# Will this change to a Trainium2 kernel pass its check?

The kernel runs 3 model parts in a row (gte, moonl, ernie) on the 8 cores of one Trainium2 chip. It is written with Tile and Bass and kept as a source tree under src/, which a build step joins into one file. The check builds it, runs it in the instruction-level simulator with the race detector on, and compares the outputs with a reference. The source before the change passes.

## The change

~~~diff
--- a/src/common/mlp.py
+++ b/src/common/mlp.py
@@ -7,17 +7,17 @@
     return k.bank.f32(b, len(cfg.GROUPS[g]) * SLOTS * cfg.TOK)
 def out(k, cfg, slot):
     return k.bank.f32(cfg.DOWN + slot, cfg.KT * cfg.TOK)
-def up_steps(k, cfg, xp, wg, wu, g, g0):
+def up_steps(k, cfg, xp, wg, wu, g, g0, a=0, b=SLOTS):
     pe, s = k.nc.tensor, k.s
     if g >= 2:
         pe.wait_ge(s.hd, g0 + g - 1)
-    for w, b, sem in ((wg, g % 2, s.gt), (wu, 2 + g % 2, s.up)):
+    for w, ps, sem in ((wg, g % 2, s.gt), (wu, 2 + g % 2, s.up)):
         for j, f in enumerate(cfg.GROUPS[g]):
             first = cfg.TILES[f]
-            dst = bank(k, cfg, b, j).rearrange("p (s n) -> p s n", s=SLOTS)
+            dst = bank(k, cfg, ps, j).rearrange("p (s n) -> p s n", s=SLOTS)[:, a:b]
             for t in range(cfg.KT):
-                last = pe.matmul(dst, w[:, t, first : first + 128], xp[:, :, t, :], start=t == 0, stop=t == cfg.KT - 1)
-                if t == cfg.KT - 1 and f == cfg.GROUPS[g][-1]:
+                last = pe.matmul(dst, w[:, t, first : first + 128], xp[:, a:b, t, :], start=t == 0, stop=t == cfg.KT - 1)
+                if t == cfg.KT - 1 and f == cfg.GROUPS[g][-1] and b == SLOTS:
                     last.then_inc(sem, 1)
                 yield
 def up_act(k, cfg, buf, g, g0):
--- a/src/common/sems.py
+++ b/src/common/sems.py
@@ -8,7 +8,7 @@
     "mtd", "op", "gt", "up", "ga", "hd", "dn", "pt", "su",
     "ro", "mt8", "mtp", "mtc", "lt", "la", "lx", "lz", "ltt", "rk", "rq", "qx", "lp", "kn", "ke", "qo_d", "qo_a", "ko", "rx", "y1", "y3",
     "fw", "fv", "fe", "fx", "fh", "fg", "fa", "fd", "fp", "fs", "mz",
-    "kp", "kev_a", "kev_d", "ep", "er", "em", "ew", "en", "er3", "ex", "eh", "ed", "ef", "ey",
+    "kp", "kev_a", "kev_d", "ep", "er", "em", "ew", "en", "ex", "eh", "ed", "ef", "ey",
     "rwp", "rw", "rwa",
     "hi", "xa", "xx1", "xs1", "xps", "xp1_1", "xp1_2", "xp1_3", "l0", "xk", "xl", "xn", "xr", "xm", "xx2", "xp2_1", "xp2_2", "xp2_3", "l1", "xmF", "xf1", "xp3_1", "xp3_2", "xp3_3", "xo", "xh", "x2A", "xf", "sent",
     "s_mix", "s_x1", "s_part", "s_lat", "s_mmix", "s_h2", "s_mpart", "s_f2",
--- a/src/ernie/attn.py
+++ b/src/ernie/attn.py
@@ -1,5 +1,6 @@
 from src.common.isa import ACT, ALU, AX, spread
 from src.common.stream import landed
+from src.moonl import mlp
 from src.ernie.config import COLS, LESS, MAXIMA, MIXED, NEW_LESS, NK, SCALE, SCORES, SEQ, SPLIT, SUMS
 PARTS = ((6, 0, SPLIT), (7, SPLIT, NK - SPLIT))
 def bank(k, part):
@@ -37,7 +38,7 @@
         for t in range(NK):
             last = pe.matmul(k.bank.f32(6, COLS)[:, 8 * j : 8 * j + 8], e.vc[:, j, t, :], e.pT[:, t, 8 * j : 8 * j + 8], start=t == 0, stop=t == NK - 1)
     last.then_inc(s.ep, 1)
-    k.fill.to(96)
+    k.fill.to(mlp.UP)
 def act(k):
     act, e, s = k.nc.scalar, k.e, k.s
     for part, (_, first, n) in enumerate(PARTS):
--- a/src/ernie/config.py
+++ b/src/ernie/config.py
@@ -4,5 +4,5 @@
 SPLIT = 6
 FT = 3
 SCALE = 0.088388348
-PROJ, SWAP, SCORES, MAXIMA, LESS, NEW_LESS, SUMS, MIXED, OUT, ROWS, TURNED, GATE, UP, DOWN, TOTAL = 1, 2, (3, 4), 5, (6, 7), 8, 9, 10, 11, 12, 13, 14, 15, 16, 17
+PROJ, SWAP, SCORES, MAXIMA, LESS, NEW_LESS, SUMS, MIXED, OUT, GATE, UP, DOWN, TOTAL = 1, 2, (3, 4), 5, (6, 7), 8, 9, 10, 11, 12, 13, 14, 15
 
--- a/src/ernie/mlp.py
+++ b/src/ernie/mlp.py
@@ -1,18 +1,21 @@
 from src.common import exchange, warm
-from src.common.exchange import FIRST_GOT
+from src.common.exchange import FIRST_GOT, GOT
 from src.common.isa import ACT, ALU
+from src.common.norms import EH2
 from src.common.stream import landed
 from src.ernie.config import DOWN, FT, GATE, TOTAL, UP
 def pe(k):
     pe, e, s = k.nc.tensor, k.e, k.s
     for name in ("ewg", "ewu", "ewd"):
         landed(k, pe, name)
-    pe.wait_ge(s.er3, 2)
+    pe.wait_ge(s.no, EH2)
+    pe.wait_ge(s.xh, GOT)
+    tokens = e.h2A[:].rearrange("p r (t n) -> p t n r", t=8)
     for w, bank in ((e.ewg, 4), (e.ewu, 5)):
-        out = k.bank.f32(bank, 72).rearrange("p (f n) -> p f n", f=FT)
+        out = k.bank.f32(bank, 72).rearrange("p (f n r) -> p f n r", f=FT, n=3)
         for f in range(FT):
             for t in range(8):
-                last = pe.matmul(out[:, f], w[:, t, f * 128 : f * 128 + 128], e.h2A[:, t, :], start=t == 0, stop=t == 7)
+                last = pe.matmul(out[:, f], w[:, t, f * 128 : f * 128 + 128], tokens[:, t], start=t == 0, stop=t == 7)
         last.then_inc(s.ep, 1)
 def pe_down(k):
     pe, e, s = k.nc.tensor, k.e, k.s
--- a/src/ernie/oproj.py
+++ b/src/ernie/oproj.py
@@ -4,7 +4,7 @@
 from src.common.isa import ACT, ALU, cast, spread
 from src.common.norms import EH2, act_rstd
 from src.common.stream import landed
-from src.ernie.config import OUT, ROWS, TURNED
+from src.ernie.config import OUT
 def out(k):
     return k.bank.f32(7, 48).rearrange("p (t n) -> p t n", t=8)
 def pe(k):
@@ -21,15 +21,7 @@
         last = pe.matmul(k.bank.f32(5, 3), k.c.ones[:], e.esq2[:, t, :], start=t == 0, stop=t == 7)
     last.then_inc(s.ns, 1)
     k.fill(24)
-    pe.wait_ge(s.no, EH2)
-    for t in range(8):
-        last = pe.transpose(k.bank.bf(4, 1024, rows=(0, 3))[:, t * 128 : t * 128 + 128], e.eh2[:, t, :], k.c.id[:])
-    last.then_inc(s.ep, 1)
     k.fill.rest()
-    pe.wait_ge(s.xh, GOT)
-    for t in range(8):
-        last = pe.transpose(k.bank.bf(6, 192)[:, 24 * t : 24 * t + 24], e.h2R[:, t * 128 : t * 128 + 128], k.c.id[:24, :24])
-    last.then_inc(s.ep, 1)
 def act(k):
     act, e, s = k.nc.scalar, k.e, k.s
     act.wait_ge(s.ex, 3)
@@ -50,20 +42,12 @@
     dve.wait_ge(s.ng, 8)
     dve.wait_ge(s.nr, 8)
     dve.tensor_tensor(e.eh2[:], e.exg2[:], spread(e.ers2[:], 1, 8), op=ALU.mult).then_inc(s.no, 1)
-def dve_rows(k):
-    dve, e, s = k.nc.vector, k.e, k.s
-    dve.wait_ge(s.ep, ROWS)
-    dve.tensor_copy(e.hrow[:], k.bank.bf(4, 1024, rows=(0, 3))).then_inc(s.er3, 1)
-def dve_all(k):
-    dve, e, s = k.nc.vector, k.e, k.s
-    dve.wait_ge(s.ep, TURNED)
-    dve.tensor_copy(e.h2A[:].rearrange("p t n -> p (t n)"), k.bank.bf(6, 192)).then_inc(s.er3, 1)
 def pool(k):
     pool, e, s = k.nc.gpsimd, k.e, k.s
     flat = lambda t: t[:].rearrange("p t n -> p (t n)")
     pool.wait_ge(s.ex, 1)
     exchange.to_partner(k, e.xoR[:], e.xoS[:], s.xo, s.sent)
-    pool.wait_ge(s.er3, 1)
-    exchange.to_all(k, e.h2R[:], e.hrow[:], s.xh, s.sent, "repeat", "R i n -> S (i R) n")
+    pool.wait_ge(s.no, EH2)
+    exchange.to_all(k, e.h2A[:], flat(e.eh2), s.xh, s.sent, "repeat", "R p f -> S p R f")
     exchange.to_first(k, [e.x2A[:, r, :] for r in range(8)], flat(e.ex2), s.x2A)
 
--- a/src/ernie/plan.py
+++ b/src/ernie/plan.py
@@ -2,19 +2,19 @@
 from src.common.isa import BF, F32, P
 from src.moonl import plan as moonl
 LATER = moonl.KEEP["latA"][0]
-KEEP = {**stack(LATER, LATER + 2 * KB, ("h2R", (24, 1024), BF)), **stack(LATER + 2 * KB, LATER + 5 * KB, ("parts", (P, 8, 192), BF)), **stack(LATER + 5 * KB, LATER + 6 * KB, ("x2A", (P, 8, 24), F32))}
+KEEP = {**stack(LATER, LATER + 2 * KB, ("h2A", (P, 8, 24), BF)), **stack(LATER + 2 * KB, LATER + 5 * KB, ("parts", (P, 8, 192), BF)), **stack(LATER + 5 * KB, LATER + 6 * KB, ("x2A", (P, 8, 24), F32))}
 KEYS = stack(W0, W1, ("kc", (P, 6, 11, 128), BF))
 QUERIES = stack(W0, W0 + 22 * KB, ("ewq", (P, 8, 1024), BF), ("ewu", (P, 8, 384), BF))
 GATE = stack(W0 + 22 * KB, W1, ("ewg", (P, 8, 384), BF))
 CACHE = stack(W3, W3 + 34 * KB, ("kT", (P, 66, 128), BF), ("vc", (P, 6, 11, 128), BF))
-SMALL = stack(W2 + 22 * KB, W3, ("ewk", (P, 8, 128), BF), ("ewv", (P, 8, 128), BF), ("ewd", (P, 3, 1024), BF), ("hrow", (3, 1024), BF))
+SMALL = stack(W2 + 22 * KB, W3, ("ewk", (P, 8, 128), BF), ("ewv", (P, 8, 128), BF), ("ewd", (P, 3, 1024), BF))
 OUT = stack(W3 + 34 * KB, END, ("ewo", (P, 8, 1024), BF))
 PARTNER = stack(moonl.BASE, moonl.ACT["x2"][0], ("x6", (P, 2, 8, 3), BF), ("xoR", (P, 8, 3), F32))
 ACTS = stack(
     moonl.FIRST_END, LAST,
     ("esq", (P, 2, 8, 3), BF), ("exg", (P, 2, 8, 3), F32), ("ers", (P, 6), F32), ("eh6", (P, 2, 8, 3), BF), ("qk", (P, 10, 6), F32), ("et", (P, 9, 6), F32), ("eq6", (P, 9, 6), BF),
     ("m1", (P, 48), F32), ("m2", (P, 48), F32), ("m3", (48, 1), F32), ("dg", (48, 48), BF), ("pT", (P, 11, 48), BF), ("pn", (P, 48), F32), ("pvn", (P, 48), F32), ("tot", (P, 48), F32),
-    ("emix", (P, 48), BF), ("xoS", (P, 8, 3), F32), ("ex2", (P, 8, 3), F32), ("esq2", (P, 8, 3), BF), ("exg2", (P, 8, 3), F32), ("ers2", (P, 3), F32), ("eh2", (P, 8, 3), BF), ("h2A", (P, 8, 24), BF),
+    ("emix", (P, 48), BF), ("xoS", (P, 8, 3), F32), ("ex2", (P, 8, 3), F32), ("esq2", (P, 8, 3), BF), ("exg2", (P, 8, 3), F32), ("ers2", (P, 3), F32), ("eh2", (P, 8, 3), BF),
     ("eact", (P, 72), F32), ("ehid", (P, 3, 24), BF), ("epart", (P, 192), BF), ("yT", (P, 8, 24), BF),
 )
 ROWS = stack(moonl.ACT["mhid"][0], moonl.ACT["mpart"][0], ("erows", (24, 1024), BF))
--- a/src/ernie/qkv.py
+++ b/src/ernie/qkv.py
@@ -15,7 +15,7 @@
     for t in range(8):
         last = pe.matmul(k.bank.f32(7, 6).rearrange("p (s n) -> p s n", s=2), k.c.ones[:], e.esq[:, :, t, :], start=t == 0, stop=t == 7)
     last.then_inc(s.ns, 1)
-    k.fill(6)
+    k.fill(8)
     for name in ("ewk", "ewv", "ewq"):
         landed(k, pe, name)
     pe.wait_ge(s.no, EH6)
@@ -26,7 +26,7 @@
             last = pe.matmul(ps[:, j], w[:, t, first : first + 128], e.eh6[:, :, t, :], start=t == 0, stop=t == 7)
             k.fill.beat(t, 4)
     last.then_inc(s.ep, 1)
-    k.fill(3)
+    k.fill(6)
     pe.wait_ge(s.er, 1)
     pe.matmul(k.bank.f32(5, 54), k.c.swap_f[:], e.qk[:, 0:9].rearrange("p j n -> p (j n)"), start=True, stop=True).then_inc(s.ep, 1)
     k.fill(2)
--- a/src/moonl/first.py
+++ b/src/moonl/first.py
@@ -7,6 +7,7 @@
 from src.ernie import keys
 from src.gte import side
 from src.moonl.config import CFG, FIRST, HIDDEN
+from src.moonl import mlp
 from src.moonl.inp import x
 SLOT = (1, 0, 2, 3)
 OWN = SLOT.index(0)
@@ -75,7 +76,7 @@
     last.then_inc(s.fd, 1)
     side.pe_mean(k)
     side.pe_squares(k)
-    k.fill(12)
+    k.fill.to(mlp.OWN)
     side.pe_rows(k)
 def act(k):
     act, m, s = k.nc.scalar, k.m, k.s
--- a/src/moonl/mlp.py
+++ b/src/moonl/mlp.py
@@ -3,12 +3,16 @@
 from src.common.isa import ALU
 from src.moonl.config import CFG
 G0, D0, P0, U0 = 4, 5, 4, 6
+OWN, UP = 64, 160
 def steps(k):
     pe, m, s = k.nc.tensor, k.m, k.s
     pe.wait_ge(s.no, norms.H2)
+    for g in range(2):
+        yield from mlp.up_steps(k, CFG, m.h2[:], m.mwg, m.mwu, g, G0, 0, 1)
     pe.wait_ge(s.xx2, 3 * GOT)
-    for g in range(len(CFG.GROUPS)):
-        yield from mlp.up_steps(k, CFG, m.h2[:], m.mwg, m.mwu, g, G0)
+    for g in range(2):
+        yield from mlp.up_steps(k, CFG, m.h2[:], m.mwg, m.mwu, g, G0, 1)
+    yield from mlp.up_steps(k, CFG, m.h2[:], m.mwg, m.mwu, 2, G0)
     yield from mlp.down_steps(k, CFG, m.mhid, m.mwd, G0)
 def act_up(k, groups, back=True):
     k.nc.scalar.preload_act_table(CFG.FUNC)
--- a/src/schedule.py
+++ b/src/schedule.py
@@ -39,9 +39,9 @@
     items += [gate(s.s_x1, 3 * SENT)] + out_w + gate_up[:3]
     items += [gate(s.s_part, 3 * SENT), gate(s.gt, 4)] + gate_up[3:] + keys[:3]
     items += [gate(s.s_lat, 4 * SENT), gate(s.up, 4)] + keys[3:] + [gate(s.mz, 1)] + down_w + e_loads.key_value_w(k)
-    items += [gate(s.vp, 4)] + values[:3] + [gate(s.s_mmix, SENT), gate(s.fh, 1)] + e_keys.gates(gate, s, 8) + queries[:2]
-    items += e_keys.gates(gate, s, len(e_keys.GROUPS)) + queries[2:]
-    last = [gate(s.s_h2, 3 * SENT), gate(s.s_f2, 4 * SENT)] + values[3:] + e_loads.out_w(k)
+    items += [gate(s.vp, 4)] + values[:3]
+    last = [gate(s.s_mmix, SENT), gate(s.fh, 1)] + e_keys.gates(gate, s, 8) + queries[:2]
+    last += e_keys.gates(gate, s, len(e_keys.GROUPS)) + queries[2:] + [gate(s.s_h2, 3 * SENT), gate(s.s_f2, 4 * SENT)] + values[3:] + e_loads.out_w(k)
     return items, last + e_loads.gate_w(k) + e_loads.up_w(k) + e_loads.down_w(k)
 def sp(k):
     nc, s = k.nc, k.s
@@ -178,9 +178,7 @@
     e_attn.dve_mix(k)
     m_mlp.dve_up(k, (1, 2))
     e_oproj.dve(k)
-    e_oproj.dve_rows(k)
     m_mlp.dve_own(k)
-    e_oproj.dve_all(k)
     m_mlp.dve_sum(k)
     m_mlp.dve_last(k)
     e_mlp.dve(k)
~~~

## Review

The change moves Ernie's h2A tile, drops the er3 semaphore, splits the up_steps matmuls and moves some loads, in the same order, from items to last. In what order do the engine streams and the load queues run in the first 80 lines of src/schedule.py?

~~~text
$ cat -n src/schedule.py | sed -n '1,80p'
1	from types import SimpleNamespace
2	from src.common import arena, attention, consts, params, sems, stream
3	from src.common import exchange, fill, warm
4	from src.common.exchange import FIRST_GOT, SENT
5	from src.ernie import attn as e_attn
6	from src.ernie import keys as e_keys
7	from src.ernie import loads as e_loads
8	from src.ernie import mlp as e_mlp
9	from src.ernie import oproj as e_oproj
10	from src.ernie import plan as e_plan
11	from src.ernie import qkv as e_qkv
12	from src.gte import attn as g_attn
13	from src.gte import loads as g_loads
14	from src.gte import mlp as g_mlp
15	from src.gte import oproj as g_oproj
16	from src.gte import plan as g_plan
17	from src.gte import qkv as g_qkv
18	from src.gte import rows as g_rows
19	from src.gte import side as g_side
20	from src.gte import turn as g_turn
21	from src.moonl import ahead as m_ahead
22	from src.moonl import attn as m_attn
23	from src.moonl import first as m_first
24	from src.moonl import inp as m_inp
25	from src.moonl import lift as m_lift
26	from src.moonl import loads as m_loads
27	from src.moonl import mlp as m_mlp
28	from src.moonl import oproj as m_oproj
29	from src.moonl import plan as m_plan
30	from src.moonl import proj as m_proj
31	from src.moonl import reorder as m_reorder
32	from src.moonl import rows as m_rows
33	def loads(k):
34	    s, gate = k.s, stream.gate
35	    out_w, gate_up, down_w, keys, queries, values = m_loads.out_w(k), m_loads.gate_up_w(k), m_loads.down_w(k), e_loads.keys(k), e_loads.queries(k), e_loads.values(k)
36	    m_queries = m_loads.queries(k)
37	    items = g_loads.own(k) + m_queries[:6]
38	    items += [gate(s.s_mix, 2 * SENT)] + m_queries[6:] + m_loads.latent(k)
39	    items += [gate(s.s_x1, 3 * SENT)] + out_w + gate_up[:3]
40	    items += [gate(s.s_part, 3 * SENT), gate(s.gt, 4)] + gate_up[3:] + keys[:3]
41	    items += [gate(s.s_lat, 4 * SENT), gate(s.up, 4)] + keys[3:] + [gate(s.mz, 1)] + down_w + e_loads.key_value_w(k)
42	    items += [gate(s.vp, 4)] + values[:3] + [gate(s.s_mmix, SENT), gate(s.fh, 1)] + e_keys.gates(gate, s, 8) + queries[:2]
43	    items += e_keys.gates(gate, s, len(e_keys.GROUPS)) + queries[2:]
44	    last = [gate(s.s_h2, 3 * SENT), gate(s.s_f2, 4 * SENT)] + values[3:] + e_loads.out_w(k)
45	    return items, last + e_loads.gate_w(k) + e_loads.up_w(k) + e_loads.down_w(k)
46	def sp(k):
47	    nc, s = k.nc, k.s
48	    first = g_loads.inputs(k) + g_loads.out_w(k) + g_loads.gate_w(k) + g_loads.up_w(k) + g_loads.down_w(k)
49	    sizes = []
50	    stream.issue(k, first, sizes, bound=None)
51	    k.pid = nc.sync.partition_id()
52	    rest, last = loads(k)
53	    k.at = stream.places(first + rest + last)
54	    stream.issue(k, rest, sizes)
55	    stream.issue(k, last, sizes, stream.CALM)
56	    nc.sync.wait_ge(s.rw, 3)
57	    nc.sync.wait_ge(s.l0, 2 * FIRST_GOT)
58	    nc.sync.nop().then_inc(s.done0, 1)
59	def pool(k):
60	    nc, s = k.nc, k.s
61	    consts.pool(k)
62	    g_qkv.pool_fill(k)
63	    g_turn.pool(k)
64	    g_qkv.pool(k, k.g.wkh, k.g.wk, "wk")
65	    g_qkv.pool(k, k.g.wqh, k.g.wq, "wq")
66	    exchange.hello(k)
67	    consts.pool_loads(k)
68	    attention.pool(k, k.ga)
69	    g_attn.pool(k)
70	    g_oproj.pool(k)
71	    m_reorder.pool(k)
72	    m_first.pool_clear(k)
73	    g_mlp.pool(k)
74	    m_inp.pool(k)
75	    m_proj.pool(k)
76	    m_lift.pool(k)
77	    g_rows.pool(k)
78	    g_side.pool_parts(k)
79	    attention.pool(k, k.ma)
80	    e_mlp.clear(k)
~~~

The engine streams likely follow the load queues in src/schedule.py. In what order do the tensor, scalar, vector and pool streams call the model parts in lines 80 to 159?

~~~text
$ cat -n src/schedule.py | sed -n '80,159p'
80	    e_mlp.clear(k)
81	    g_side.pool_sum(k)
82	    m_attn.pool(k)
83	    m_oproj.pool(k)
84	    m_first.pool(k)
85	    e_oproj.pool(k)
86	    m_mlp.pool(k, (0, 1, 2))
87	    m_rows.pool(k)
88	    e_mlp.pool(k)
89	    m_rows.pool_done(k)
90	    for sem, sends in ((s.s_mpart, 3), (s.s_f2, 4), (s.sent, 18)):
91	        nc.gpsimd.wait_ge(sem, sends * SENT)
92	def pe(k):
93	    k.pid_pe = k.nc.tensor.partition_id()
94	    k.nc.tensor.wait_ge(k.s.ones, 1)
95	    warm.keep(k, 6, 7)
96	    g_turn.pe(k, (0, 1, 2))
97	    g_turn.pe_biases(k)
98	    g_turn.pe_tables(k)
99	    g_qkv.pe(k, 0)
100	    g_turn.pe(k, (3, 4))
101	    g_qkv.pe(k, 1)
102	    g_qkv.pe(k, 2)
103	    g_qkv.pe_values(k)
104	    g_attn.pe(k, k.ga)
105	    g_turn.pe_own(k)
106	    params.pe(k)
107	    g_oproj.pe(k)
108	    g_mlp.pe(k)
109	    m_inp.pe(k)
110	    m_proj.pe(k)
111	    g_rows.pe(k)
112	    g_side.pe_down(k)
113	    e_keys.pe(k, e_keys.EARLY)
114	    m_lift.pe(k)
115	    m_attn.pe(k, k.ma)
116	    m_oproj.pe(k)
117	    k.fill.give(m_mlp.steps(k))
118	    m_first.pe(k)
119	    e_qkv.pe(k)
120	    e_attn.pe(k)
121	    e_oproj.pe(k)
122	    e_mlp.pe(k)
123	    m_rows.pe(k)
124	    e_mlp.pe_down(k)
125	    e_mlp.finish_pe(k)
126	def act(k):
127	    consts.act_loads(k)
128	    k.nc.scalar.preload_act_table_set("natural_log_exp_and_others")
129	    g_turn.act(k)
130	    g_qkv.act(k)
131	    attention.act(k, k.ga)
132	    g_turn.act_own(k)
133	    g_oproj.act(k)
134	    g_mlp.act(k)
135	    m_inp.act(k)
136	    m_proj.act(k)
137	    g_side.act_parts(k)
138	    e_keys.act(k, e_keys.EARLY)
139	    m_lift.act(k)
140	    m_ahead.act_exp(k)
141	    attention.act(k, k.ma)
142	    m_oproj.act(k)
143	    g_side.act_squares(k)
144	    g_side.act_rstd(k)
145	    e_qkv.act(k)
146	    m_mlp.act_up(k, (0,))
147	    e_attn.act(k)
148	    m_mlp.act_up(k, (1, 2))
149	    e_oproj.act(k)
150	    m_mlp.act_parts(k, (0, 1, 2))
151	    e_mlp.act(k)
152	    m_rows.act(k)
153	    e_mlp.act_part(k)
154	    e_mlp.finish_act(k)
155	def dve(k):
156	    k.pid_dve = k.nc.vector.partition_id()
157	    g_turn.dve(k)
158	    g_qkv.dve(k)
159	    attention.dve(k, k.ga)
~~~

Lines 117 to 125 show the fill steps given from m_mlp.steps, then m_first, e_qkv, e_attn, e_oproj, e_mlp on PE; in the pool stream e_oproj runs after m_first and before m_mlp. How does fill.py define to, rest, beat and the call form, given that the change sets limits OWN = 64 and UP = 160?

~~~text
$ cat -n src/common/fill.py | sed -n '1,20p'
1	def run(steps):
2	    for _ in steps:
3	        pass
4	def some(steps, n):
5	    for _ in range(n):
6	        next(steps)
7	class Fill:
8	    def __init__(self):
9	        self.give(iter(()))
10	    def give(self, steps):
11	        self.steps, self.taken = steps, 0
12	    def __call__(self, n):
13	        for _ in range(n):
14	            self.taken += next(self.steps, self) is not self
15	    def beat(self, i, every):
16	        self(i % every == every - 1)
17	    def to(self, n):
18	        self(n - self.taken)
19	    def rest(self):
20	        run(self.steps)
~~~

The stream order was shown in src/schedule.py, and the change splits up_steps by token slots in src/common/mlp.py. Which banks, waits and increments do up_steps, up_act, down_steps and the rest of src/common/mlp.py use?

~~~text
$ cat -n src/common/mlp.py | sed -n '1,66p'
1	from src.common.isa import ALU
2	SLOTS = 4
3	def bank(k, cfg, b, j):
4	    n = SLOTS * cfg.TOK
5	    return k.bank.f32(b, n, at=j * n)
6	def whole(k, cfg, b, g):
7	    return k.bank.f32(b, len(cfg.GROUPS[g]) * SLOTS * cfg.TOK)
8	def out(k, cfg, slot):
9	    return k.bank.f32(cfg.DOWN + slot, cfg.KT * cfg.TOK)
10	def up_steps(k, cfg, xp, wg, wu, g, g0):
11	    pe, s = k.nc.tensor, k.s
12	    if g >= 2:
13	        pe.wait_ge(s.hd, g0 + g - 1)
14	    for w, b, sem in ((wg, g % 2, s.gt), (wu, 2 + g % 2, s.up)):
15	        for j, f in enumerate(cfg.GROUPS[g]):
16	            first = cfg.TILES[f]
17	            dst = bank(k, cfg, b, j).rearrange("p (s n) -> p s n", s=SLOTS)
18	            for t in range(cfg.KT):
19	                last = pe.matmul(dst, w[:, t, first : first + 128], xp[:, :, t, :], start=t == 0, stop=t == cfg.KT - 1)
20	                if t == cfg.KT - 1 and f == cfg.GROUPS[g][-1]:
21	                    last.then_inc(sem, 1)
22	                yield
23	def up_act(k, cfg, buf, g, g0):
24	    act, s = k.nc.scalar, k.s
25	    src = whole(k, cfg, g % 2, g)
26	    act.wait_ge(s.gt, g0 + g + 1)
27	    if g >= 2:
28	        act.wait_ge(s.hd, g0 + g - 1)
29	    act.activation(buf[:, g % 2, : src.shape[1]], src, cfg.FUNC).then_inc(s.ga, 1)
30	def up_dve(k, cfg, buf, hid, g, g0):
31	    dve, s = k.nc.vector, k.s
32	    src, tiles = whole(k, cfg, 2 + g % 2, g), cfg.GROUPS[g]
33	    dve.wait_ge(s.up, g0 + g + 1)
34	    dve.wait_ge(s.ga, g0 + g + 1)
35	    dst = hid[:, tiles[0] : tiles[-1] + 1, :].rearrange("p m n -> p (m n)")
36	    dve.tensor_tensor(dst, buf[:, g % 2, : src.shape[1]], src, op=ALU.mult).then_inc(s.hd, 1)
37	def down_steps(k, cfg, hid, wd, g0):
38	    pe, s = k.nc.tensor, k.s
39	    for slot in cfg.ORDER:
40	        ps = out(k, cfg, slot)
41	        for g, tiles in enumerate(cfg.GROUPS):
42	            if slot == cfg.ORDER[0]:
43	                pe.wait_ge(s.hd, g0 + (max(g + 1, len(cfg.GROUPS) - 1) if cfg.DOWN < 4 else g + 1))
44	            for f in tiles:
45	                for m in range(cfg.KT):
46	                    last = pe.matmul(ps[:, m * cfg.TOK : (m + 1) * cfg.TOK], wd[:, f, m * 128 : (m + 1) * 128], hid[:, f, slot * cfg.TOK : (slot + 1) * cfg.TOK],
47	                                     start=f == 0 and m == 0, stop=f == len(cfg.TILES) - 1 and m == cfg.KT - 1)
48	                    if f == len(cfg.TILES) - 1 and m == cfg.KT - 1:
49	                        last.then_inc(s.dn, 1)
50	                    yield
51	def part_act(k, cfg, part, j, d0):
52	    act, s = k.nc.scalar, k.s
53	    x = cfg.ORDER[j]
54	    act.wait_ge(s.dn, d0 + j + 1)
55	    act.copy(part[:, x - 1], out(k, cfg, x)).then_inc(s.pt, 1)
56	def own_dve(k, cfg, x, u, d0):
57	    k.nc.vector.wait_ge(k.s.dn, d0 + SLOTS)
58	    k.nc.vector.tensor_tensor(u, x, out(k, cfg, 0), op=ALU.add).then_inc(k.s.su, 1)
59	def sum_dve(k, cfg, x, recv, u, arrived, u0):
60	    dve, s = k.nc.vector, k.s
61	    for j in range(2):
62	        slot = cfg.ORDER[j]
63	        dve.wait_ge(arrived[slot - 1], 16)
64	        if u0 + j:
65	            dve.wait_ge(s.su, u0 + j)
66	        dve.tensor_tensor(u, u if j else x, recv[:, slot - 1], op=ALU.add).then_inc(s.su, 1)
~~~

The stream order was shown in src/schedule.py line 118 with m_first.pe directly after the fill steps are given. What does src/moonl/first.py wait for, in which banks does it write, and where does it call fill?

~~~text
$ cat -n src/moonl/first.py | sed -n '1,80p'
1	from src.common import exchange
2	from src.common.consts import col
3	from src.common.exchange import GOT
4	from src.common.isa import ALU, BF, F32, cast, spread
5	from src.common.norms import TABLES, rms_act, rms_pe
6	from src.common.stream import landed
7	from src.ernie import keys
8	from src.gte import side
9	from src.moonl.config import CFG, FIRST, HIDDEN
10	from src.moonl.inp import x
11	SLOT = (1, 0, 2, 3)
12	OWN = SLOT.index(0)
13	N = 8 * FIRST
14	COLS = len(SLOT) * FIRST
15	def normed(k):
16	    return k.m.hF[:, :, 0 : N // 2].bitcast(BF).rearrange("p b (t n) -> p b t n", t=8)
17	def residual(k):
18	    return k.m.hF[:, :, N // 2 : N // 2 + N]
19	def down(k):
20	    return k.bank.f32(6, 8 * COLS).rearrange("p (m b n) -> p b m n", m=8, b=len(SLOT))
21	def columns(ap):
22	    return ap.rearrange("p (t n) -> p t n", t=8)
23	def own(k):
24	    return columns(residual(k)[:, OWN])
25	def dve_residual(k, out):
26	    dve = k.nc.vector
27	    dve.wait_ge(k.s.fw, 5)
28	    for a, b in ((0, 6), (6, 8)):
29	        dve.tensor_tensor(own(k)[:, a:b], out[:, a:b, 0:FIRST], x(k, a, b - 1)[:, :, 0:FIRST], op=ALU.add).then_inc(k.s.fx, 1)
30	def act_norm(k):
31	    act, m, s = k.nc.scalar, k.m, k.s
32	    act.wait_ge(s.fx, 2)
33	    rms_act(k, 2, 1, own(k), columns(m.fsq[:]), m.frs[:], k.bank.f32(3, FIRST, at=480), 8, k.c.eps[:, 1:2])
34	def pe_squares(k):
35	    rms_pe(k, 2, 1, columns(k.m.fsq[:]), k.bank.f32(3, FIRST, at=480), range(8))
36	def dve_norm(k):
37	    dve, m, s = k.nc.vector, k.m, k.s
38	    dve.wait_ge(s.fx, 2)
39	    dve.tensor_tensor(columns(m.fxg[:]), own(k), cast(col(k, "moonl_g_m"), FIRST), op=ALU.mult).then_inc(s.ng, 1)
40	    dve.wait_ge(s.ng, 4)
41	    dve.wait_ge(s.nr, 4)
42	    dve.tensor_tensor(normed(k)[:, OWN], columns(m.fxg[:]), spread(m.frs[:], 1, 8), op=ALU.mult).then_inc(s.fh, 1)
43	def pool_send(k):
44	    m, s = k.m, k.s
45	    k.nc.gpsimd.wait_ge(s.fh, 1)
46	    exchange.to_die(k, [(x, m.hF[:, SLOT.index(x)], m.hF[:, OWN], s.xf1) for x in range(1, 4)], s.sent)
47	def pool_clear(k):
48	    k.nc.gpsimd.wait_ge(k.s.op, 1)
49	    k.nc.gpsimd.memset(k.m.mwd[:, 5], 0.0).then_inc(k.s.mz, 1)
50	    k.nc.gpsimd.memset(k.m.land1[:].bitcast(F32), 0.0).then_inc(k.s.mz, 1)
51	def half(k, w, b):
52	    out = k.bank.f32(b, len(HIDDEN) * COLS).rearrange("p (f b n) -> p f b n", f=len(HIDDEN), b=len(SLOT))
53	    for f, first in enumerate(HIDDEN):
54	        for t in range(8):
55	            last = k.nc.tensor.matmul(out[:, f], w[:, t, first : first + 128], normed(k)[:, :, t, :], start=t == 0, stop=t == 7)
56	    last.then_inc(k.s.fg, 1)
57	def pe_gate(k):
58	    pe, m, s = k.nc.tensor, k.m, k.s
59	    for name in ("mwg", "mwu", "mwd"):
60	        landed(k, pe, name)
61	    pe.wait_ge(s.kev_a, len(keys.ON_ACT))
62	    pe.wait_ge(s.kev_d, len(keys.ON_DVE))
63	    pe.wait_ge(s.fh, 1)
64	    pe.wait_ge(s.xf1, 3 * GOT)
65	    half(k, m.mwg, 4)
66	def pe_up(k):
67	    half(k, k.m.mwu, 5)
68	def pe(k):
69	    pe, m, s = k.nc.tensor, k.m, k.s
70	    pe.wait_ge(s.fa, 2)
71	    out = k.bank.f32(6, 8 * COLS).rearrange("p (m c) -> p m c", m=8)
72	    for f in range(len(HIDDEN)):
73	        for i in range(8):
74	            last = pe.matmul(out[:, i], m.mwd[:, f, i * 128 : i * 128 + 128], m.fhid[:, f, :], start=f == 0 and i == 0, stop=f == len(HIDDEN) - 1 and i == 7)
75	    last.then_inc(s.fd, 1)
76	    side.pe_mean(k)
77	    side.pe_squares(k)
78	    k.fill(12)
79	    side.pe_rows(k)
80	def act(k):
~~~

The earlier prints show that gt and up for group 0 now come only with the second part of the split, so fill counts between OWN and the attention decide a stop. How many fill steps does src/ernie/qkv.py take, and around which waits?

~~~text
$ cat -n src/ernie/qkv.py | sed -n '1,48p'
1	from src.common.consts import col
2	from src.common.isa import ACT, ALU, cast, spread
3	from src.common.norms import EH6, act_rstd
4	from src.common.stream import landed
5	from src.ernie.config import PROJ, SWAP
6	def act(k):
7	    act, e, s = k.nc.scalar, k.e, k.s
8	    act.wait_ge(s.y3, 1)
9	    act.activation(e.esq[:], e.x6[:], ACT.Square).then_inc(s.nq, 1)
10	    act.wait_ge(s.ns, 10)
11	    act_rstd(k, k.bank.f32(7, 6), 1024, k.c.eps[:, 1:2], 6, e.ers[:])
12	def pe(k):
13	    pe, e, s = k.nc.tensor, k.e, k.s
14	    pe.wait_ge(s.nq, 7)
15	    for t in range(8):
16	        last = pe.matmul(k.bank.f32(7, 6).rearrange("p (s n) -> p s n", s=2), k.c.ones[:], e.esq[:, :, t, :], start=t == 0, stop=t == 7)
17	    last.then_inc(s.ns, 1)
18	    k.fill(6)
19	    for name in ("ewk", "ewv", "ewq"):
20	        landed(k, pe, name)
21	    pe.wait_ge(s.no, EH6)
22	    ps = k.bank.f32(4, 60).rearrange("p (j s n) -> p j s n", j=10, s=2)
23	    for j in range(10):
24	        w, first = ((e.ewq, 128 * j), (e.ewk, 0), (e.ewv, 0))[max(0, j - 7)]
25	        for t in range(8):
26	            last = pe.matmul(ps[:, j], w[:, t, first : first + 128], e.eh6[:, :, t, :], start=t == 0, stop=t == 7)
27	            k.fill.beat(t, 4)
28	    last.then_inc(s.ep, 1)
29	    k.fill(3)
30	    pe.wait_ge(s.er, 1)
31	    pe.matmul(k.bank.f32(5, 54), k.c.swap_f[:], e.qk[:, 0:9].rearrange("p j n -> p (j n)"), start=True, stop=True).then_inc(s.ep, 1)
32	    k.fill(2)
33	def dve(k):
34	    dve, e, s = k.nc.vector, k.e, k.s
35	    dve.wait_ge(s.y3, 1)
36	    dve.tensor_tensor(e.exg[:], e.x6[:], spread(cast(col(k, "ernie_g_a"), 3), 1, 2), op=ALU.mult).then_inc(s.ng, 1)
37	    dve.wait_ge(s.ng, 7)
38	    dve.wait_ge(s.nr, 7)
39	    dve.tensor_tensor(e.eh6[:], e.exg[:], spread(e.ers[:].rearrange("p (s n) -> p s n", s=2), 2, 8), op=ALU.mult).then_inc(s.no, 1)
40	def dve_turn(k):
41	    dve, e, s = k.nc.vector, k.e, k.s
42	    dve.wait_ge(s.ep, PROJ)
43	    dve.tensor_copy(e.qk[:].rearrange("p j n -> p (j n)"), k.bank.f32(4, 60)).then_inc(s.er, 1)
44	    dve.wait_ge(s.er, 1)
45	    dve.tensor_scalar(e.et[:], e.qk[:, 0:9], k.c.ecs[:, 0:1], None, op0=ALU.mult).then_inc(s.er, 1)
46	    dve.wait_ge(s.er, 2)
47	    dve.wait_ge(s.ep, SWAP)
48	    dve.scalar_tensor_tensor(e.eq6[:].rearrange("p j n -> p (j n)"), k.bank.f32(5, 54), k.c.ecs[:, 1:2], e.et[:].rearrange("p j n -> p (j n)"), op0=ALU.mult, op1=ALU.add).then_inc(s.er, 1)
~~~

The pool and PE orders were shown in src/schedule.py, while the DVE order after line 159 has not been printed. In what order does DVE run the group-0 dve_up, e_attn, e_oproj and the own sum in lines 155 to 211?

~~~text
$ cat -n src/schedule.py | sed -n '155,211p'
155	def dve(k):
156	    k.pid_dve = k.nc.vector.partition_id()
157	    g_turn.dve(k)
158	    g_qkv.dve(k)
159	    attention.dve(k, k.ga)
160	    params.dve(k)
161	    g_oproj.dve(k)
162	    g_mlp.dve(k)
163	    m_inp.dve(k)
164	    g_side.dve_hidden(k)
165	    m_proj.dve(k)
166	    g_rows.dve(k)
167	    e_keys.dve(k, e_keys.EARLY)
168	    m_lift.dve(k)
169	    m_ahead.dve_max(k)
170	    attention.dve(k, k.ma)
171	    m_oproj.dve(k)
172	    m_first.dve(k)
173	    e_qkv.dve(k)
174	    g_side.dve_rows(k)
175	    m_mlp.dve_up(k, (0,))
176	    e_qkv.dve_turn(k)
177	    e_attn.dve(k)
178	    e_attn.dve_mix(k)
179	    m_mlp.dve_up(k, (1, 2))
180	    e_oproj.dve(k)
181	    e_oproj.dve_rows(k)
182	    m_mlp.dve_own(k)
183	    e_oproj.dve_all(k)
184	    m_mlp.dve_sum(k)
185	    m_mlp.dve_last(k)
186	    e_mlp.dve(k)
187	    m_rows.dve(k)
188	    e_mlp.dve_part(k)
189	    m_rows.dve_land(k)
190	    e_mlp.finish_dve(k)
191	def run(tc, ins, outs):
192	    nc = tc.nc
193	    k = SimpleNamespace(tc=tc, nc=nc, ins=ins, outs=outs, s=sems.make(tc), bank=arena.Banks(nc), tables=consts.tables(nc), fill=fill.Fill())
194	    k.c, k.g, k.m, k.e = (arena.place(nc, p) for p in (consts.PLAN, g_plan.PLAN, m_plan.PLAN, e_plan.PLAN))
195	    s = k.s
196	    k.ga, k.ma = g_attn.describe(k), m_attn.describe(k)
197	    placed = [t[:] for part in (k.c, k.g, k.m, k.e) for t in vars(part).values()] + [k.bank.all[:]]
198	    rows = {s.done0: k.g.land0[:], s.done1: k.m.land1[:]}
199	    done = {(sem, 1): [t] for sem, t in rows.items()} | {(s.done2, 2): [t for t in placed if all(t.tensor.name != r.tensor.name for r in rows.values())]}
200	    with tc.tile_critical(name="layers", done=done):
201	        for program in (sp, pool, pe, act, dve):
202	            program(k)
203	    out = outs[0][:, :].rearrange("(j r) d -> j r d", r=8)
204	    out1 = outs[1][:, :].rearrange("(i r) d -> i r d", r=8)
205	    with tc.If(k.pid == 0):
206	        for r in (0, 4):
207	            nc.sync.dma_start(out[16:80, r : r + 4], k.g.land0[0:64, r : r + 4])
208	        nc.sync.dma_start(out[0:16], k.g.land0[64:80])
209	        nc.sync.dma_start(out1[:, 0:4], k.m.land1[0:64])
210	    nc.scalar.dma_start(outs[2][:, :], k.e.erows[:])
211	    nc.scalar.dma_start(out1[:, 4:8], k.m.land1[64:128])
~~~

The DVE print puts dve_up for group 0 ahead of e_qkv.dve_turn, so er 1 needs up 5; with 8, 20 and 6 steps after 64 the wait in qkv.py line 30 stands at step 98. Which banks do the side functions called around fill.to(OWN) use, since banks 1 to 3 are now written there?

~~~text
$ cat -n src/gte/side.py | sed -n '1,80p'
1	from src.common import exchange, norms
2	from src.common.consts import col
3	from src.common.exchange import GOT
4	from src.common.isa import ALU
5	from src.gte.config import CFG, HIDDEN, SIDE
6	COLS = 4 * SIDE
7	RUN, PART, SUMS = 5, 4, 3
8	def hidden(k, bank):
9	    return k.bank.f32(bank, len(HIDDEN) * COLS)
10	def down(k):
11	    return k.bank.f32(0, 6 * COLS).rearrange("p (m x n) -> p x m n", m=6, x=4)
12	def first_half(k, w, bank, sem):
13	    out = hidden(k, bank).rearrange("p (f x n) -> p f x n", f=len(HIDDEN), x=4)
14	    for f, first in enumerate(HIDDEN):
15	        for t in range(6):
16	            last = k.nc.tensor.matmul(out[:, f], w[:, t, first : first + 128], k.g.x1S[:, :, t, :], start=t == 0, stop=t == 5)
17	    last.then_inc(sem, 1)
18	def pe_gate(k):
19	    k.nc.tensor.wait_ge(k.s.no, norms.X1S)
20	    k.nc.tensor.wait_ge(k.s.xs1, 3 * GOT)
21	    first_half(k, k.g.wg, 2, k.s.gt)
22	def pe_up(k):
23	    first_half(k, k.g.wu, 3, k.s.up)
24	def act_gate(k):
25	    k.nc.scalar.wait_ge(k.s.gt, len(CFG.GROUPS) + 1)
26	    k.nc.scalar.activation(k.g.actS[:], hidden(k, 2), CFG.FUNC).then_inc(k.s.ga, 1)
27	def dve_hidden(k):
28	    dve, g, s = k.nc.vector, k.g, k.s
29	    dve.wait_ge(s.up, len(CFG.GROUPS) + 1)
30	    dve.wait_ge(s.ga, len(CFG.GROUPS) + 1)
31	    dve.tensor_tensor(g.hidS[:].rearrange("p f n -> p (f n)"), g.actS[:], hidden(k, 3), op=ALU.mult).then_inc(s.hd, 1)
32	def pe_down(k):
33	    pe, g, s = k.nc.tensor, k.g, k.s
34	    pe.wait_ge(s.hd, len(CFG.GROUPS) + 1)
35	    out = k.bank.f32(0, 6 * COLS).rearrange("p (m c) -> p m c", m=6)
36	    for m in range(6):
37	        for f in range(6):
38	            last = pe.matmul(out[:, m], g.wd[:, f, m * 128 : m * 128 + 128], g.hidS[:, f, :], start=f == 0, stop=f == 5)
39	    last.then_inc(s.dn, 1)
40	def act_parts(k):
41	    act, g, s = k.nc.scalar, k.g, k.s
42	    act.wait_ge(s.dn, RUN)
43	    act.copy(g.partS[:].rearrange("p x (m n) -> p x m n", m=6), down(k)[:, 1:4])
44	    act.copy(g.ownS[:], down(k)[:, 0]).then_inc(s.pt, 1)
45	def pool_parts(k):
46	    g, s = k.g, k.s
47	    k.nc.gpsimd.wait_ge(s.pt, PART)
48	    exchange.to_die(k, [(x, g.psumS[:, x - 1], g.partS[:, x - 1], s.xps) for x in range(1, 4)], s.sent)
49	def received(k):
50	    return k.g.psumS[:].rearrange("p x (t n) -> p x t n", t=6)
51	def pool_sum(k):
52	    pool, g, s = k.nc.gpsimd, k.g, k.s
53	    pool.wait_ge(s.no, norms.X1F)
54	    pool.wait_ge(s.xps, 3 * GOT)
55	    for j, more in enumerate((g.ownS[:], received(k)[:, 0], received(k)[:, 1])):
56	        if j:
57	            pool.wait_ge(s.su, SUMS + j)
58	        pool.tensor_tensor(g.x1F[:], g.x1F[:], more, op=ALU.add).then_inc(s.su, 1)
59	def dve_total(k):
60	    k.nc.vector.wait_ge(k.s.su, SUMS + 3)
61	    norms.ln_dve_sum(k, k.g.x1F[:], received(k)[:, 2], k.g.zbS[:], k.g.zS[:])
62	def sums(k):
63	    return k.bank.f32(7, SIDE, at=256), k.bank.f32(1, SIDE, at=256)
64	def pe_mean(k):
65	    norms.ln_pe_mean(k, [(k.s.zb, 3, k.g.zbS[:])], sums(k)[0])
66	def dve_center(k):
67	    norms.ln_dve_center(k, 2, 3, k.g.zS[:], k.g.cS[:], sums(k)[0])
68	def act_squares(k):
69	    norms.ln_act_squares(k, 2, k.g.cS[:], k.g.sqS[:])
70	def pool_gain(k):
71	    norms.ln_pool(k, 2, 3, k.g.cS[:], k.g.xgS[:], col(k, "gte_g_m"))
72	def pe_squares(k):
73	    norms.ln_pe_squares(k, 2, 3, k.g.sqS[:], sums(k)[1])
74	def act_rstd(k):
75	    norms.ln_act_rstd(k, 2, 3, 768, k.g.rsS[:], sums(k)[1], k.c.eps[:, 0:1])
76	def dve_out(k):
77	    norms.ln_dve_out(k, 2, 3, k.g.cS[:], k.g.xgS[:], k.g.rsS[:], col(k, "gte_b_m"), ((k.g.y0S[:], slice(0, SIDE)),))
78	def turned(k):
79	    return k.bank.bf(6, 768, rows=(0, SIDE))
80	def pe_rows(k):
~~~

In the printed code m_oproj runs on PE, ACT, DVE and pool just ahead of the fill steps. Which banks does src/moonl/oproj.py use, and what count of no results?

~~~text
$ cat -n src/moonl/oproj.py | sed -n '1,61p'
1	from src.common import exchange
2	from src.common.consts import col
3	from src.common.exchange import GOT
4	from src.common.isa import ALU, cast
5	from src.common.norms import H2, rms_act, rms_dve, rms_pe
6	from src.common.stream import landed
7	from src.ernie import keys
8	from src.gte import side
9	from src.moonl import ahead, first
10	from src.moonl.inp import x
11	def out(k):
12	    return k.bank.f32(0, 512).rearrange("p (t n) -> p t n", t=8)
13	def pe(k):
14	    pe, m, s = k.nc.tensor, k.m, k.s
15	    landed(k, pe, "mwo")
16	    pe.wait_ge(s.dg, 16)
17	    pe.wait_ge(s.nm, 5)
18	    ahead.pe_out(k)
19	    keys.pe(k, keys.LATE[0:2])
20	    first.pe_squares(k)
21	    keys.pe(k, keys.LATE[2:])
22	    pe.wait_ge(s.xm, GOT)
23	    for r in range(8):
24	        last = pe.transpose(k.bank.bf(6, 512)[:, 64 * r : 64 * r + 64], m.mixR[:, r, :], k.c.id[:64, :64])
25	    last.then_inc(s.mtd, 1)
26	    first.pe_gate(k)
27	    pe.wait_ge(s.mtd, 4)
28	    for j in range(8):
29	        for r in range(8):
30	            last = pe.matmul(out(k)[:, j, :], m.mwo[:, r, j * 128 : j * 128 + 128], m.mixT[:, r, :], start=r == 0, stop=r == 7)
31	    last.then_inc(s.op, 1)
32	    first.pe_up(k)
33	    rms_pe(k, 2, 2, m.sq2[:], k.bank.f32(1, 64), range(8))
34	def act(k):
35	    m, s = k.m, k.s
36	    first.act_norm(k)
37	    keys.act(k, keys.LATE)
38	    k.nc.scalar.wait_ge(s.mtd, 3)
39	    k.nc.scalar.copy(m.mixT[:].rearrange("p r n -> p (r n)"), k.bank.bf(6, 512)).then_inc(s.mtd, 1)
40	    first.act(k)
41	    k.nc.scalar.wait_ge(s.rx, 2)
42	    rms_act(k, 2, 2, m.x2[:], m.sq2[:], m.rs2[:], k.bank.f32(1, 64), 8, k.c.eps[:, 1:2])
43	def dve(k):
44	    dve, m, s = k.nc.vector, k.m, k.s
45	    first.dve_residual(k, ahead.out(k))
46	    keys.dve(k, keys.LATE[0:2])
47	    first.dve_norm(k)
48	    keys.dve(k, keys.LATE[2:])
49	    side.dve_total(k)
50	    dve.wait_ge(s.op, 2)
51	    for a, b in ((0, 5), (6, 7)):
52	        dve.tensor_tensor(m.x2[:, a : b + 1], out(k)[:, a : b + 1], x(k, a, b), op=ALU.add).then_inc(s.rx, 1)
53	    dve.wait_ge(s.rx, 2)
54	    dve.tensor_tensor(m.xg2[:], m.x2[:], cast(col(k, "moonl_g_m"), 64), op=ALU.mult).then_inc(s.ng, 1)
55	    first.dve_hidden(k)
56	    rms_dve(k, 2, 2, m.xg2[:], m.rs2[:], m.h2[:, 0])
57	def pool(k):
58	    first.pool_send(k)
59	    k.nc.gpsimd.wait_ge(k.s.no, H2)
60	    exchange.to_die(k, [(x, k.m.h2[:, x], k.m.h2[:, 0], k.s.xx2) for x in range(1, 4)], k.s.s_h2)
61	    side.pool_gain(k)
~~~

Line 63 of side.py puts the side squares sum in bank 1 at column 256, while steps 33 to 48 of the own pass go to a bank g % 2 of group 1. Which waits stand in ln_pe_squares, ln_act_rstd and ln_dve_out of src/common/norms.py, so that a read of bank 1 is ordered or not?

~~~text
$ cat -n src/common/norms.py | sed -n '1,62p'
1	from src.common import warm
2	from src.common.isa import ACT, ALU, cast, spread
3	TABLES = "natural_log_exp_and_others"
4	X1M, X1S, X1, X1F, Y0, H, H2, Y0S, EH6, EH2 = range(1, 11)
5	def colsum(nc, out, ones, src, tiles, start=True, stop=True):
6	    for j, t in enumerate(tiles):
7	        last = nc.tensor.matmul(out, ones, src[:, t, :], start=start and j == 0, stop=stop and j == len(tiles) - 1)
8	    return last
9	def act_rstd(k, total, count, eps, n, rs):
10	    act, s = k.nc.scalar, k.s
11	    act.activation(rs, total, ACT.Ln, bias=eps, scale=1.0 / count).then_inc(s.nl, 1)
12	    act.wait_ge(s.nl, n + 1)
13	    act.activation(rs, rs, ACT.Exp, scale=-0.5).then_inc(s.nr, 1)
14	def ln_pe_mean(k, srcs, out):
15	    for j, (sem, count, view) in enumerate(srcs):
16	        k.nc.tensor.wait_ge(sem, count)
17	        last = colsum(k.nc, out, k.c.ones[:], view, range(view.shape[1]), j == 0, j == len(srcs) - 1)
18	    last.then_inc(k.s.ns, 1)
19	def ln_pe_squares(k, ln, rms, sq, out):
20	    k.nc.tensor.wait_ge(k.s.nq, ln + rms + 1)
21	    colsum(k.nc, out, k.c.ones[:], sq, range(sq.shape[1])).then_inc(k.s.ns, 1)
22	def ln_act_squares(k, ln, c, sq):
23	    k.nc.scalar.wait_ge(k.s.nc, ln + 1)
24	    k.nc.scalar.activation(sq, c, ACT.Square).then_inc(k.s.nq, 1)
25	def ln_act_rstd(k, ln, rms, count, rs, out, eps):
26	    k.nc.scalar.wait_ge(k.s.ns, 2 * ln + rms + 2)
27	    act_rstd(k, out, count, eps, ln + rms, rs)
28	def ln_pool(k, ln, rms, c, xg, gain):
29	    pool, s = k.nc.gpsimd, k.s
30	    pool.wait_ge(s.nc, ln + 1)
31	    pool.tensor_tensor(xg, c, cast(gain, c.shape[2]), op=ALU.mult).then_inc(s.ng, 1)
32	def ln_dve_sum(k, a, b, zb, z):
33	    k.nc.vector.tensor_tensor(zb, a, b, op=ALU.add).then_inc(k.s.zb, 1)
34	    k.nc.vector.tensor_tensor(z, a, b, op=ALU.add).then_inc(k.s.nz, 1)
35	def ln_dve_center(k, ln, rms, z, c, total):
36	    dve, s = k.nc.vector, k.s
37	    n = z.shape[1]
38	    dve.wait_ge(s.ns, 2 * ln + rms + 1)
39	    dve.wait_ge(s.nz, ln + 1)
40	    dve.scalar_tensor_tensor(c, spread(total, 1, n), -1.0 / (128 * n), z, op0=ALU.mult, op1=ALU.add).then_inc(s.nc, 1)
41	def ln_dve_out(k, ln, rms, c, xg, rs, bias, outs):
42	    dve, s = k.nc.vector, k.s
43	    dve.wait_ge(s.ng, ln + rms + 1)
44	    dve.wait_ge(s.nr, ln + rms + 1)
45	    dve.tensor_tensor(c, xg, spread(rs, 1, c.shape[1]), op=ALU.mult).then_inc(s.nt, 1)
46	    dve.wait_ge(s.nt, ln + 1)
47	    for out, cols in outs:
48	        dve.tensor_tensor(out, c[:, :, cols], cast(bias, out.shape[2]), op=ALU.add).then_inc(s.no, 1)
49	def rms_act(k, ln, rms, x, sq, rs, psum, tiles, eps):
50	    act, s = k.nc.scalar, k.s
51	    act.activation(sq, x, ACT.Square).then_inc(s.nq, 1)
52	    act.wait_ge(s.ns, 2 * ln + rms + 1)
53	    act_rstd(k, psum, 128 * tiles, eps, ln + rms, rs)
54	def rms_pe(k, ln, rms, sq, psum, tiles):
55	    nc, s = k.nc, k.s
56	    nc.tensor.wait_ge(s.nq, ln + rms + 1)
57	    colsum(nc, psum, k.c.ones[:], sq, tiles).then_inc(s.ns, 1)
58	def rms_dve(k, ln, rms, xg, rs, out):
59	    dve, s = k.nc.vector, k.s
60	    dve.wait_ge(s.ng, ln + rms + 1)
61	    dve.wait_ge(s.nr, ln + rms + 1)
62	    dve.tensor_tensor(out, xg, spread(rs, 1, xg.shape[1]), op=ALU.mult).then_inc(s.no, 1)
~~~

What does src/moonl/config.py name for KT, TOK, TILES, GROUPS, DOWN and ORDER, that is, how many tiles has each group?

~~~text
$ grep -rnE . src/moonl/config.py
1:from types import SimpleNamespace
2:from src.common.isa import ACT
3:KT, TOK = 8, 64
4:HIDDEN = [128 * f for f in range(5)] + [576]
5:GROUPS = [(0, 1), (2, 3), (4, 5)]
6:FIRST = 3
7:FUNC = ACT.Silu
8:SCALE = 0.132680694
9:BLOCKS = 4
10:CFG = SimpleNamespace(KT=KT, TOK=TOK, TILES=HIDDEN, GROUPS=GROUPS, FUNC=FUNC, DOWN=0, ORDER=(1, 3, 2, 0))
~~~

The norms print shows nr incremented on ACT in act_rstd and waited for on DVE in ln_dve_out, and no fill step waits on it. Which waits on nr, no and nl occur in the whole of src/, and is any of them on PE ahead of step 41?

~~~text
$ grep -rnE 'wait_ge\((k\.)?s\.(nr|no|nl|ns|hd),' src
src/gte/side.py:19:    k.nc.tensor.wait_ge(k.s.no, norms.X1S)
src/gte/side.py:34:    pe.wait_ge(s.hd, len(CFG.GROUPS) + 1)
src/gte/side.py:53:    pool.wait_ge(s.no, norms.X1F)
src/gte/side.py:83:    pe.wait_ge(s.no, norms.Y0S)
src/gte/mlp.py:15:    pe.wait_ge(s.no, norms.X1M)
src/gte/mlp.py:17:    pe.wait_ge(s.nr, 1)
src/gte/mlp.py:48:    dve.wait_ge(s.no, norms.X1)
src/gte/rows.py:4:    pe.wait_ge(s.no, norms.Y0)
src/gte/oproj.py:62:        k.nc.gpsimd.wait_ge(s.no, n)
src/ernie/qkv.py:10:    act.wait_ge(s.ns, 10)
src/ernie/qkv.py:21:    pe.wait_ge(s.no, EH6)
src/ernie/qkv.py:38:    dve.wait_ge(s.nr, 7)
src/ernie/oproj.py:24:    pe.wait_ge(s.no, EH2)
src/ernie/oproj.py:37:    act.wait_ge(s.ns, 11)
src/ernie/oproj.py:51:    dve.wait_ge(s.nr, 8)
src/moonl/proj.py:11:    pe.wait_ge(s.no, H)
src/moonl/proj.py:18:    pe.wait_ge(s.hd, 4)
src/moonl/first.py:41:    dve.wait_ge(s.nr, 4)
src/moonl/mlp.py:8:    pe.wait_ge(s.no, norms.H2)
src/moonl/inp.py:11:    k.nc.scalar.wait_ge(k.s.no, Y0)
src/moonl/inp.py:25:    dve.wait_ge(s.no, Y0)
src/moonl/oproj.py:59:    k.nc.gpsimd.wait_ge(k.s.no, H2)
src/common/mlp.py:13:        pe.wait_ge(s.hd, g0 + g - 1)
src/common/mlp.py:28:        act.wait_ge(s.hd, g0 + g - 1)
src/common/mlp.py:43:                pe.wait_ge(s.hd, g0 + (max(g + 1, len(cfg.GROUPS) - 1) if cfg.DOWN < 4 else g + 1))
src/common/norms.py:12:    act.wait_ge(s.nl, n + 1)
src/common/norms.py:26:    k.nc.scalar.wait_ge(k.s.ns, 2 * ln + rms + 2)
src/common/norms.py:38:    dve.wait_ge(s.ns, 2 * ln + rms + 1)
src/common/norms.py:44:    dve.wait_ge(s.nr, ln + rms + 1)
src/common/norms.py:52:    act.wait_ge(s.ns, 2 * ln + rms + 1)
src/common/norms.py:61:    dve.wait_ge(s.nr, ln + rms + 1)
~~~

The list shows waits of PE on no in side.py line 83 and moonl/mlp.py line 8, and none on nr between the side squares and step 41. Does the check report the bank 1 race that these lines predict?

## Verdict

1. The change raises the fill in first.py line 78 from 12 to 64 steps, ahead of side.pe_rows. The 64 steps are groups 0 and 1, gate and up, two tiles of 8 each.
2. side.pe_squares writes its sum to bank 1 from column 256 (side.py 63); ACT reads it in act_rstd after ns.
3. Before, the 12 steps stayed in bank 0; the next fill came after pe_rows, whose wait on no Y0S covers dve_out, its nr wait and so the ACT read.
4. Now steps 33 to 48 write bank 1 and steps 41 to 48 write its columns 256 to 319. The fill waits only for no H2, incremented by DVE before the side centre; nothing orders the ACT read before them. This should fire.
5. Counts: er 1 needs up 5 at step 96, and 64+8+20+6=98 steps precede qkv.py line 30, so no stop. hd 5 at step 129 comes from dve_up(0), ahead of e_attn.
6. h2A: order n r equals the old row order; PE waits for no EH2 and xh.
7. Load gates keep their order.

Forecast: data race.

## The check

~~~text
tile_stack_gte_moonl_ernie.py: 47 modules, 2202 lines
E   concourse.bass_interp.WorkerRaceCondition: Worker process crashed during simulation: 1 (exit code 1), 2 (exit code 1), 3 (exit code 1), 4 (exit code 1), 5 (exit code 1), 6 (exit code 1), 7 (exit code 1), 8 (exit code 1)
E   Worker 1 raised bass_rust.PsumBankConflict: PSUM bank conflict (core 0): PE WRITE(banks) and the earlier Activation READ(banks) both use PSUM bank 1, partitions 0-31, and nothing orders them: the earlier instruction is Activation instruction #113 and engine PE is only synchronized with Activation instructions through #112. Two engines may not access one 2048-byte PSUM bank within the same 32-partition quadrant at the same time, reads included and whether or not their bytes overlap (here partitions 0-127 on Activation and 0-127 on PE): the bank is one single-ported RAM per partition and the hardware does not arbitrate. On trn2 the NEFF runs to completion and NRT reports TRAINIUM_NC_ERROR_TYPE_PSUM_COLLISION (NRT_EXEC_COMPLETED_WITH_ERR, code 1004), a colliding read can return corrupted data and a colliding Activation or DVE write is mostly dropped; measured for every pairing of a PE write, an Activation read or write and a DVE read or write in one block, clean across quadrants and across banks. Order the two with a semaphore wait, or put them on different banks. (neuron-cc's sched
E   Prior Instruction I-10346 : ACT Activation wait:S[ns]>=9 out=[dt.float32@timed_kernel/rsS_171_set:[[16, 128], [1, 16]]] in=[dt.float32@banks_set+768:[[4096, 128], [1, 16]], dt.float32@timed_kernel/eps_109_set:[[2, 128], [1, 1]], 0.0013020833333333333, 0] func=ActivationFunctionType.Ln  update:S[nl]++1 layer=timed_kernel
E   Current Instruction I-9353 :  PE Matmult out=[dt.float32@banks_set+512:[[4096, 128], [1, 64]]] in=[dt.bfloat16@timed_kernel/h2_224_set:[[2048, 128], [1, 64]], dt.bfloat16@timed_kernel/mwg_188_set+256:[[5632, 128], [1, 128]]] start_tensor_calc=True stop_tensor_calc=False tile_size=(128, 128) tile_position=(0, 0)  layer=timed_kernel
E   Prior READ AP: PhysicalAccessPattern(ap=[[4096, 128], [1, 16]], offset=768, dtype=dt.float32, dynamic_ap_info=None, memref='banks', memsetref='banks_set', shape_register=None, bass_ap=None)
E   Current WRITE AP: PhysicalAccessPattern(ap=[[4096, 128], [1, 64]], offset=512, dtype=dt.float32, dynamic_ap_info=None, memref='banks', memsetref='banks_set', shape_register=None, bass_ap=None)
E   Prior Instruction Traceback:
E     File "test_sim_stack_gte_moonl_ernie.py", line 1161, in test_tile_stack_gte_moonl_ernie
E       _rtest()
E     File "test_sim_stack_gte_moonl_ernie.py", line 867, in test_tile_stack_gte_moonl_ernie
E       _ret = tile_stack_gte_moonl_ernie_kernel(tc, ins, outs)
E     File "src/main.py:6, in tile_stack_gte_moonl_ernie_kernel
E       schedule__run(tc, ins, outs)
E     File "src/schedule.py:200, in schedule__run
E       program(k)
E     File "src/schedule.py:144, in schedule__act
E       gte_side__act_rstd(k)
E     File "src/gte/side.py:75, in gte_side__act_rstd
E       common_norms__ln_act_rstd(k, 2, 3, 768, k.g.rsS[:], gte_side__sums(k)[1], k.c.eps[:, 0:1])
E     File "src/common/norms.py:27, in common_norms__ln_act_rstd
E       common_norms__act_rstd(k, out, count, eps, ln + rms, rs)
E     File "src/common/norms.py:11, in common_norms__act_rstd
E       act.activation(rs, total, common_isa__ACT.Ln, bias=eps, scale=1.0 / count).then_inc(s.nl, 1)
E   Current Instruction Traceback:
E     File "test_sim_stack_gte_moonl_ernie.py", line 1161, in test_tile_stack_gte_moonl_ernie
E       _rtest()
E     File "test_sim_stack_gte_moonl_ernie.py", line 867, in test_tile_stack_gte_moonl_ernie
E       _ret = tile_stack_gte_moonl_ernie_kernel(tc, ins, outs)
E     File "src/main.py:6, in tile_stack_gte_moonl_ernie_kernel
E       schedule__run(tc, ins, outs)
E     File "src/schedule.py:200, in schedule__run
E       program(k)
E     File "src/schedule.py:118, in schedule__pe
E       moonl_first__pe(k)
E     File "src/moonl/first.py:79, in moonl_first__pe
E       k.fill.to(moonl_mlp__OWN)
E     File "src/common/fill.py:18, in to
E       self(n - self.taken)
E     File "src/common/fill.py:14, in __call__
E       self.taken += next(self.steps, self) is not self
...
E       yield from common_mlp__up_steps(k, moonl_config__CFG, m.h2[:], m.mwg, m.mwu, g, moonl_mlp__G0, 0, 1)
E     File "src/common/mlp.py:19, in common_mlp__up_steps
E       last = pe.matmul(dst, w[:, t, first : first + 128], xp[:, a:b, t, :], start=t == 0, stop=t == cfg.KT - 1)
E   (The other workers' errors are in this exception's `raised`, and on stderr.)
1 failed
~~~

## Finding the cause

The check reported a bank conflict: PE step 33, a write of bank 1, met the ACT Ln read of bank 1 (word 768 of the banks tensor), unordered; the message counts accesses to one bank within one 32-partition quadrant, whether or not their bytes overlap. Which banks, engines and waits do the key transposes use, in case another bank such as 7 is needed for the squares sum?

~~~text
$ grep -rnE 'bank|wait_ge|k\.s\.|LATE|EARLY|GROUPS' src/ernie/keys.py
2:GROUPS = [list(range(g, min(g + 4, 66))) for g in range(0, 66, 4)]
3:EARLY, LATE = range(8), range(8, len(GROUPS))
4:BANKS = {EARLY: (4, 5, 6, 7), LATE: (2, 4, 7, 5)}
6:ON_ACT = tuple(g for g in range(len(GROUPS)) if g not in ON_DVE)
10:    banks, i = BANKS[part], g - part[0]
11:    return banks[i % len(banks)], g - len(banks) if i >= len(banks) else None
12:def bank(k, g):
13:    return k.bank.f32(where(g)[0], 128 * len(GROUPS[g]))
17:    for sem, groups in ((k.s.kev_d, ON_DVE), (k.s.kev_a, ON_ACT)):
19:            engine.wait_ge(sem, groups.index(g) + 1)
23:        if g == EARLY[0]:
25:            pe.wait_ge(s.lx, 1)
26:            pe.wait_ge(s.lz, 1)
27:            pe.wait_ge(s.rw, 1)
31:        for x, n in enumerate(GROUPS[g]):
32:            last = pe.matmul(bank(k, g)[:, 128 * x : 128 * x + 128], e.kc[:, n // 11, n % 11, :], k.c.id[:], start=True, stop=True)
37:            engine.wait_ge(k.s.kp, g + 1)
38:            first = GROUPS[g][0]
39:            copy(k.e.kT[:, first : first + len(GROUPS[g])].rearrange("p t n -> p (t n)"), bank(k, g)).then_inc(sem, 1)
41:    take(k, k.nc.scalar, k.nc.scalar.copy, k.s.kev_a, ON_ACT, part)
43:    take(k, k.nc.vector, k.nc.vector.tensor_copy, k.s.kev_d, ON_DVE, part)
~~~

The side.py print showed side.sums with one sum in bank 7 and one in bank 1. Which lines in src/ call sums or name bank 7, so that moving the second sum into bank 7 can be weighed?

~~~text
$ grep -rnE 'sums\(k\)|def sums|(f32|bf)\(7,|\(7, SPLIT|6 \+ [a-z]|warm\.keep|BANKS' src
src/gte/side.py:62:def sums(k):
src/gte/side.py:63:    return k.bank.f32(7, SIDE, at=256), k.bank.f32(1, SIDE, at=256)
src/gte/side.py:65:    norms.ln_pe_mean(k, [(k.s.zb, 3, k.g.zbS[:])], sums(k)[0])
src/gte/side.py:67:    norms.ln_dve_center(k, 2, 3, k.g.zS[:], k.g.cS[:], sums(k)[0])
src/gte/side.py:73:    norms.ln_pe_squares(k, 2, 3, k.g.sqS[:], sums(k)[1])
src/gte/side.py:75:    norms.ln_act_rstd(k, 2, 3, 768, k.g.rsS[:], sums(k)[1], k.c.eps[:, 0:1])
src/gte/turn.py:15:    return k.bank.bf(6 + j, 640)
src/gte/turn.py:26:        warm.keep(k, WARM[n], 5)
src/gte/mlp.py:25:    warm.keep(k, 3, 1)
src/gte/mlp.py:30:    warm.keep(k, 6, 1)
src/gte/attn.py:33:        return k.bank.f32(6 + h % 2, 195).rearrange("p (x d) -> p x d", d=65)
src/gte/rows.py:6:        last = pe.transpose(k.bank.bf(7, 768, rows=(0, 64))[:, t * 128 : t * 128 + 128], g.y0M[:, t, :], k.c.id[:])
src/gte/rows.py:11:    dve.tensor_copy(g.rows[0:64], k.bank.bf(7, 768, rows=(0, 64))).then_inc(s.rw, 1)
src/gte/qkv.py:4:BANKS = ((4, 5), (6, 7), (0, 1))
src/gte/qkv.py:5:VBANKS = ((2, (0, 1)), (3, (2, 3)), (4, (4,)))
src/gte/qkv.py:7:    return k.bank.f32(BANKS[b][part], 320)
src/gte/qkv.py:9:    bank, tiles = VBANKS[i]
src/gte/qkv.py:35:    for i, (_, tiles) in enumerate(VBANKS):
src/gte/qkv.py:52:    for i, (_, tiles) in enumerate(VBANKS):
src/gte/oproj.py:8:def sums(k, bank):
src/gte/oproj.py:14:    warm.keep(k, 6, 5)
src/gte/oproj.py:23:    warm.keep(k, 2, 5)
src/gte/oproj.py:31:    warm.keep(k, 3, 5)
src/gte/oproj.py:33:    warm.keep(k, 4, 5)
src/gte/oproj.py:35:    warm.keep(k, 6, 5)
src/ernie/mlp.py:23:    y = k.bank.f32(7, 192).rearrange("p (t n) -> p t n", t=8)
src/ernie/mlp.py:35:    act.copy(e.epart[:], k.bank.f32(7, 192)).then_inc(s.ed, 1)
src/ernie/mlp.py:59:    warm.keep(k, 6, 0)
src/ernie/attn.py:5:PARTS = ((6, 0, SPLIT), (7, SPLIT, NK - SPLIT))
src/ernie/qkv.py:11:    act_rstd(k, k.bank.f32(7, 6), 1024, k.c.eps[:, 1:2], 6, e.ers[:])
src/ernie/qkv.py:16:        last = pe.matmul(k.bank.f32(7, 6).rearrange("p (s n) -> p s n", s=2), k.c.ones[:], e.esq[:, :, t, :], start=t == 0, stop=t == 7)
src/ernie/oproj.py:9:    return k.bank.f32(7, 48).rearrange("p (t n) -> p t n", t=8)
src/ernie/keys.py:4:BANKS = {EARLY: (4, 5, 6, 7), LATE: (2, 4, 7, 5)}
src/ernie/keys.py:9:    part = next(x for x in BANKS if g in x)
src/ernie/keys.py:10:    banks, i = BANKS[part], g - part[0]
src/moonl/attn.py:24:        return k.bank.f32(6 + h, 260).rearrange("p (b d) -> p b d", d=65)
src/moonl/inp.py:21:    warm.keep(k, 5, 7)
src/schedule.py:95:    warm.keep(k, 6, 7)
~~~

The sums grep showed bank 7 next written by e_qkv.pe, after pe_rows with its Y0S wait, and the DVE mean read comes before the squares via nc and nq. Which waits order src/moonl/rows.py, whose banks start at 2, after the er3 waits are gone?

~~~text
$ cat -n src/moonl/rows.py | sed -n '1,35p'
1	from src.common import exchange
2	from src.common.exchange import FIRST_GOT
3	from src.moonl.mlp import P0
4	def landing(k, r):
5	    return k.m.land1[64 * (r // 4) : 64 * (r // 4) + 64, r % 4, :]
6	def half(k, x):
7	    return k.bank.bf(2 + x, 512, rows=(0, 64))
8	def pe(k):
9	    pe, m, s = k.nc.tensor, k.m, k.s
10	    pe.wait_ge(s.pt, P0 + 3)
11	    pe.wait_ge(s.y1, 1)
12	    for x in range(2):
13	        for t in range(4):
14	            last = pe.transpose(half(k, x)[:, t * 128 : t * 128 + 128], m.y1T[:, 4 * x + t, :], k.c.id[:])
15	        last.then_inc(s.rwp, 1)
16	def act(k):
17	    k.nc.scalar.wait_ge(k.s.rwp, 4)
18	    k.nc.scalar.copy(k.m.mrows[:, 512:1024], half(k, 1)).then_inc(k.s.rwa, 1)
19	def dve(k):
20	    k.nc.vector.wait_ge(k.s.rwp, 3)
21	    k.nc.vector.tensor_copy(k.m.mrows[:, 0:512], half(k, 0)).then_inc(k.s.rw, 1)
22	def dve_land(k):
23	    dve, m, s = k.nc.vector, k.m, k.s
24	    dve.wait_ge(s.rw, 4)
25	    dve.wait_ge(s.rwa, 1)
26	    dve.tensor_copy(landing(k, 0), m.mrows[:]).then_inc(s.rw, 1)
27	def pool(k):
28	    k.nc.gpsimd.wait_ge(k.s.rw, 4)
29	    k.nc.gpsimd.wait_ge(k.s.rwa, 1)
30	    exchange.to_first(k, [landing(k, r) for r in range(8)], k.m.mrows[:], k.s.l1)
31	def pool_done(k):
32	    pool, s = k.nc.gpsimd, k.s
33	    pool.wait_ge(s.rw, 5)
34	    pool.wait_ge(s.l1, FIRST_GOT)
35	    pool.sem_inc(s.done1, 1)
~~~

The rows.py lines showed PE waiting for pt 7 and y1 ahead of banks 2 and 3, so er3 was not needed there. Sums in side.py line 63 can put both in bank 7. Does the kernel pass once the squares sum has left bank 1?

The message names a PE matmul from fill.to(OWN) in first.py line 79 (step 33, bank 1, word 512 of the banks tensor), unordered with the ACT Ln in norms.py line 11, called from side.act_rstd, which reads bank 1 from word 768 of the banks tensor, column 256 of the bank. side.py line 63 puts the squares sum there. The raise from 12 fill steps to 64 set it off: 12 steps stayed in bank 0, and later steps came after pe_rows with its wait for Y0S, hence after the ACT read. In the patch the sum goes to bank 7 at 256+SIDE. The mean read there by DVE is over before PE writes the squares (nc, then nq 6), and the next bank 7 write, in e_qkv.pe, comes after the wait for Y0S.

~~~diff
--- a/src/gte/side.py
+++ b/src/gte/side.py
@@ -60,7 +60,7 @@
     k.nc.vector.wait_ge(k.s.su, SUMS + 3)
     norms.ln_dve_sum(k, k.g.x1F[:], received(k)[:, 2], k.g.zbS[:], k.g.zS[:])
 def sums(k):
-    return k.bank.f32(7, SIDE, at=256), k.bank.f32(1, SIDE, at=256)
+    return k.bank.f32(7, SIDE, at=256), k.bank.f32(7, SIDE, at=256 + SIDE)
 def pe_mean(k):
     norms.ln_pe_mean(k, [(k.s.zb, 3, k.g.zbS[:])], sums(k)[0])
 def dve_center(k):
~~~

The bank 1 conflict should disappear and the own pass keeps its 64 steps; the kernel likely passes. The risk left is the h2A write on a peer over latA, whose order across cores was not fully read.

~~~text
tile_stack_gte_moonl_ernie.py: 47 modules, 2202 lines
Relative error of output 0 in the simulator: 3.686e-03
Relative error of output 1 in the simulator: 6.474e-03
Relative error of output 2 in the simulator: 8.240e-03
1 passed
~~~

## Why

In src/moonl/first.py the change replaces fill(12) with fill.to(OWN), 64 steps, ahead of side.pe_rows. The group 1 gate steps among them write PSUM bank 1, where src/gte/side.py kept the side squares sum, read by ACT in act_rstd. The changed kernel's run stopped with PsumBankConflict: the PE write from word 512 of the banks tensor and the ACT read from word 768 were unordered in bank 1, though their bytes do not overlap. Moving only the sum to bank 7, with all 64 steps kept, passed.

The verdict saw the missing order but forecast a data race; the run reported a bank conflict, at step 33.

Here the early fill steps failed where they wrote the squares sum's bank before pe_rows' wait for Y0S, and held where they stayed in bank 0 until that wait or the sum lay in bank 7.

Read before the verdict: src/schedule.py:1-80, src/schedule.py:80-159, src/common/fill.py:1-20, src/common/mlp.py:1-66, src/moonl/first.py:1-80, src/ernie/qkv.py:1-48, src/schedule.py:155-211, src/gte/side.py:1-80, src/moonl/oproj.py:1-61, src/common/norms.py:1-62.
